# Will this change to a Trainium2 kernel pass its check?

The kernel runs 3 model parts in a row (tinystar, lstm, stablelm) on the 8 cores of one Trainium2 chip. It is written with Tile and Bass and kept as a source tree under src/, which a build step joins into one file. The check builds it, runs it in the instruction-level simulator with the race detector on, and compares the outputs with a reference. The source before the change passes.

## The change

~~~diff
--- /dev/null
+++ b/src/common/moves.py
@@ -0,0 +1,16 @@
+from src.common.types import P
+def turn(s, c, out, tiles, rows=slice(0, P)):
+    n, at = rows.stop - rows.start, 0
+    for t in tiles:
+        cols = t.shape[-1]
+        last = s.lanes.nc.tensor.transpose(out[0:cols, at:at + n], t, c.ident[rows, rows])
+        at += n
+    return s.pe.mark(last)
+def copy(s, lane, out, in_):
+    nc = s.lanes.nc
+    return lane.mark((nc.scalar.copy if lane is s.act else nc.vector.tensor_copy)(out, in_))
+def copy_after(s, lane, out, in_, *counts):
+    for other, n in counts:
+        lane.wait(other, n)
+    return copy(s, lane, out, in_)
+
--- a/src/common/norm.py
+++ b/src/common/norm.py
@@ -1,5 +1,6 @@
 from contextlib import nullcontext
-from src.common.types import P, Act, Alu
+from src.common import moves
+from src.common.types import Act, Alu
 def stats(s, chunks, p, eps):
     for i, x in enumerate(chunks):
         s.dve.mark(s.lanes.nc.vector.bn_stats(p.st[:, i, :], x))
@@ -19,9 +20,7 @@
 def turn(s, c, bank, ps, tiles, ready):
     s.claim(s.pe, bank)
     s.pe.wait(s.dve, ready)
-    for n, t in enumerate(tiles):
-        last = s.lanes.nc.tensor.transpose(ps[:, n * P:(n + 1) * P], t, c.ident[:])
-    return s.pe.mark(last)
+    return moves.turn(s, c, ps, tiles)
 def scale(s, lane, out, ps, gain, bias):
     nc = s.lanes.nc
     if lane is s.dve:
--- a/src/common/vectors.py
+++ /dev/null
@@ -1,8 +0,0 @@
-from src.common.types import BF16, F32, P
-def columns(nc, ident, rows, out, ps, dmas):
-    n = rows.shape[0]
-    for first, view in dmas:
-        nc.sync.dma_start(out=rows[first:first + view.shape[0], :], in_=view)
-    nc.tensor.transpose(ps[:, 0:n], rows[:], ident[0:n, 0:n])
-    nc.vector.tensor_copy(out[:], ps[:, 0:n])
-
--- a/src/duet.py
+++ b/src/duet.py
@@ -40,14 +40,14 @@
     def pieces(self):
         low, high = (0, 1), (2, 3)
         return (
-            (self.pump(3), self.second_drive, self.own_inputs(0), self.by_step(2), self.by_step(3), self.drive(1, low), self.turn(3)),
-            (self.pump(3), self.own_inputs(1), self.drive(1, high), self.turn(6)),
-            (self.pump(3), self.project(0), self.first_rows, self.by_step(4), self.by_step(5), self.drive(2, low)),
-            (self.pump(3), self.own_inputs(2), self.drive(2, high), self.statistics, self.turn(5)),
-            (self.pump(3), self.by_step(6), self.by_step(7), self.drive(3, low), self.turned),
-            (self.pump(3), self.own_inputs(3), self.drive(3, high), self.qkv(0), self.turn(3)),
-            (self.pump(3), self.project(1), self.qkv(1)),
-            (self.pump(3), self.project(2), self.qkv(2), self.rotate),
+            (self.pump(2), self.second_drive, self.own_inputs(0), self.by_step(2), self.by_step(3), self.drive(1, low), self.turn(3)),
+            (self.pump(2), self.own_inputs(1), self.drive(1, high), self.turn(6)),
+            (self.pump(2), self.project(0), self.first_rows, self.by_step(4), self.by_step(5), self.drive(2, low)),
+            (self.pump(2), self.own_inputs(2), self.drive(2, high), self.statistics, self.turn(5)),
+            (self.pump(2), self.by_step(6), self.by_step(7), self.drive(3, low), self.turned),
+            (self.pump(2), self.own_inputs(3), self.drive(3, high), self.qkv(0), self.turn(3)),
+            (self.pump(2), self.project(1), self.qkv(1)),
+            (self.pump(2), self.project(2), self.qkv(2), self.rotate),
         )
     def sends(self):
         ls, sl, gather = self.ls, self.sl, self.exchange.gather
--- a/src/lstm/cell.py
+++ b/src/lstm/cell.py
@@ -1,3 +1,4 @@
+from src.common import moves
 from src.common.types import P, Act, Alu
 from src.lstm.config import CELL, FORGET, FT, IN, KT, OUT, PER, PITCH, SEQS
 def gates_of(arena, i):
@@ -9,8 +10,7 @@
 def by_step(s, lane, p, i, t):
     src = p.xt[2 * i + t]
     view = src[:].rearrange("p r (f b) -> p f b r", f=FT)
-    do = {s.dve: s.lanes.nc.vector.tensor_copy, s.act: s.lanes.nc.scalar.copy, s.pool: s.lanes.nc.gpsimd.tensor_copy}[lane]
-    n = lane.mark(do(p.xs[i][:, t].rearrange("p f (b r) -> p f b r", r=8), view))
+    n = moves.copy(s, lane, p.xs[i][:, t].rearrange("p f (b r) -> p f b r", r=8), view)
     s.done(lane, p.xs[i], src)
     return n
 def drive(s, arena, c, p, i, quarters, steps=(0, 1)):
--- a/src/lstm/project.py
+++ b/src/lstm/project.py
@@ -1,4 +1,5 @@
 import concourse.bass as bass
+from src.common import moves
 from src.common.types import P, Alu
 from src.lstm.config import FT, KT, SEQS
 def own_columns(s, c, p, i, lane):
@@ -16,22 +17,17 @@
                                                   p.xown[:, 2 * i:2 * i + 2, :].rearrange("p t b -> p (t b)"), Alu.add, Alu.add))
     s.pe.wait(s.dve, n)
     ps = arena.bank16(bank)[0:SEQS, 0:2 * P]
-    for t in range(2):
-        last = nc.tensor.transpose(ps[:, t * P:(t + 1) * P], p.yt[:, t, :], c.ident[:])
-    n = s.pe.mark(last)
-    s.act.wait(s.pe, n)
-    s.give(bank, s.act, s.act.mark(nc.scalar.copy(p.y1[i][:].rearrange("p t u -> p (t u)"), ps)))
+    n = moves.turn(s, c, ps, [p.yt[:, t, :] for t in range(2)])
+    s.give(bank, s.act, moves.copy_after(s, s.act, p.y1[i][:].rearrange("p t u -> p (t u)"), ps, (s.pe, n)))
     s.done(s.pe, p.w_own, p.state[i], p.yt, c.ident, arena.pairs[bank // 2])
     s.done(s.dve, p.yt, p.b_own, p.xown, arena.pairs[bank // 2])
     s.hand(s.act, p.y1[i])
     s.done(s.act, arena.pairs[bank // 2])
 def first_rows(s, arena, c, p, bank):
-    nc = s.lanes.nc
     ps = arena.bank16(bank)[:, 0:P]
     s.claim(s.pe, bank)
-    n = s.pe.mark(nc.tensor.transpose(ps, p.yt[:].rearrange("p t b -> p (t b)")[:, 0:P], c.ident[:]))
-    s.dve.wait(s.pe, n)
-    s.give(bank, s.dve, s.dve.mark(nc.vector.tensor_copy(p.first[:], ps)))
+    n = moves.turn(s, c, ps, [p.yt[:].rearrange("p t b -> p (t b)")[:, 0:P]])
+    s.give(bank, s.dve, moves.copy_after(s, s.dve, p.first[:], ps, (s.pe, n)))
     s.done(s.pe, p.yt)
     s.hand(s.dve, p.first)
 
--- a/src/lstm/start.py
+++ b/src/lstm/start.py
@@ -1,25 +1,21 @@
+from src.common import moves
 from src.common.order import Section
 from src.common.types import P
 from src.lstm import cell
 from src.lstm.config import EARLY, FIRST_I, FT, KT, PER, SEQS
 def turned(lanes, arena, c, p, x, exchange):
-    nc = lanes.nc
     half = FT // 2 * P
     with Section(lanes, "handover") as s:
-        ready = [s.act.mark(nc.scalar.copy(p.y0[:, 0:half], x[0][:])), s.dve.mark(nc.vector.tensor_copy(p.y0[:, half:], x[1][:]))]
+        ready = [moves.copy(s, s.act, p.y0[:, 0:half], x[0][:]), moves.copy(s, s.dve, p.y0[:, half:], x[1][:])]
         s.done(s.act, x[0])
         s.done(s.dve, x[1])
         for h, lane in enumerate((s.act, s.dve)):
             s.pe.wait(lane, ready[h])
-            ps = arena.bank16(6 + h)
-            for f in range(FT // 2):
-                at = (3 * h + f) * P
-                last = nc.tensor.transpose(ps[:, f * P:(f + 1) * P], p.y0[:, at:at + P], c.ident[:])
-            n = s.pe.mark(last)
+            n = moves.turn(s, c, arena.bank16(6 + h), [p.y0[:, (3 * h + f) * P:(3 * h + f + 1) * P] for f in range(FT // 2)])
             lane.wait(s.pe, n)
-        for h, (lane, do) in enumerate(((s.act, nc.scalar.copy), (s.dve, nc.vector.tensor_copy))):
+        for h, lane in enumerate((s.act, s.dve)):
             src = arena.bank16(6 + h)[:, 0:half].rearrange("p (f i) -> p f i", i=P)[:, :, FIRST_I:].rearrange("p f (s b) -> p f s b", b=PER)
-            lane.mark(do(p.xsend[:].rearrange("p s f b -> p f s b")[:, 3 * h:3 * h + 3], src))
+            moves.copy(s, lane, p.xsend[:].rearrange("p s f b -> p f s b")[:, 3 * h:3 * h + 3], src)
             s.done(lane, p.xsend)
         s.done(s.act, p.y0, arena.pairs[3])
         s.done(s.dve, p.y0, arena.pairs[3])
@@ -32,17 +28,13 @@
     nc = lanes.nc
     with Section(lanes, "start_state") as s:
         ps = arena.bank16(4)
-        for k in range(KT):
-            last = nc.tensor.transpose(ps[:, k * SEQS:(k + 1) * SEQS], p.h0[k // 4][:, k % 4 * P:(k % 4 + 1) * P], c.ident[0:SEQS, 0:SEQS])
-        n = s.pe.mark(last)
-        s.dve.wait(s.pe, n)
-        s.dve.mark(nc.vector.tensor_copy(p.h0t[:].rearrange("p k b -> p (k b)"), ps[:, 0:KT * SEQS]))
+        n = moves.turn(s, c, ps, [p.h0[k // 4][:, k % 4 * P:(k % 4 + 1) * P] for k in range(KT)], slice(0, SEQS))
+        moves.copy_after(s, s.dve, p.h0t[:].rearrange("p k b -> p (k b)"), ps[:, 0:KT * SEQS], (s.pe, n))
         ps = arena.bank16(5)
         nc.tensor.transpose(ps[:, 0:SEQS], p.c0[:], c.ident[0:SEQS, 0:SEQS])
         n = s.pe.mark(nc.tensor.transpose(ps[:, SEQS:SEQS + 1], p.b_row[:], c.ident[0:1, 0:1]))
-        s.act.wait(s.pe, n)
-        s.act.mark(nc.scalar.copy(p.cell[0][:], ps[:, 0:SEQS]))
-        s.act.mark(nc.scalar.copy(p.b_own[:], ps[:, SEQS:SEQS + 1]))
+        moves.copy_after(s, s.act, p.cell[0][:], ps[:, 0:SEQS], (s.pe, n))
+        moves.copy(s, s.act, p.b_own[:], ps[:, SEQS:SEQS + 1])
         cell.fold(s, p)
         s.done(s.pe, *p.h0, p.c0, p.b_row, c.ident, arena.pairs[2])
         s.done(s.dve, p.h0t, arena.pairs[2])
--- a/src/schedule.py
+++ b/src/schedule.py
@@ -20,16 +20,15 @@
     halves = stablelm_load.cache(sl.keys, ins["stablelm_k_past"], 2)
     keys = [halves[i:i + 2] for i in range(0, len(halves), 2)]
     values = stablelm_load.cache(sl.values, ins["stablelm_v_past"], 2)
-    halves, w_o = stablelm_load.weights(ins, sl)
+    w_q, w_k, w_v, w_o = stablelm_load.weights(ins, sl)
     slots = ts.slots.tensors
     for load in values[12:14]:
         load.over(sl.w[2])
     w_back, w_in, h0a, h0b, c0, *rest = lstm_load.loads(ins, c, ls)
-    start = [c0.over(slots[6]), *rest, h0a.over(slots[0]), h0b.over(slots[1])]
-    duet = [*keys[5], halves[0], *keys[6], halves[1], *keys[7], *halves[2:]]
+    start = [c0.over(slots[6]), *rest, w_v.over(slots[6]), h0a.over(slots[0]), w_q.over(slots[0]), h0b.over(slots[1]), w_k.over(slots[1])]
     wkv, w_q1, w_o1 = second[:3]
     return [*first, wkv, *keys[0], w_q1, w_o1, *keys[1], *second[3:9], w_back, w_in, *keys[2], *keys[3], *second[9:], *keys[4], *start,
-            *duet, *values, w_o]
+            *(half for pair in keys[5:] for half in pair), *values, w_o]
 def run(tc, ins, outs):
     nc = tc.nc
     arena, lanes = Arena(nc), Lanes(tc)
@@ -38,7 +37,7 @@
     c = Consts(lanes, arena)
     stream = Stream(lanes)
     stream.add(all_loads(ins, c, ts, ls, sl))
-    keys = Keys(lanes, arena, c, sl)
+    keys = Keys(arena, c, sl)
     buffers = [*(t[:] for t in (*ts.kvall, *ls.xt, *ls.state, sl.x, *sl.mixall, sl.y2all)), *outputs.buffers()]
     vectors = lanes.dma("sl_vectors")
     with Exchange(tc, SENDS, buffers) as exchange:
--- a/src/stablelm/attend.py
+++ b/src/stablelm/attend.py
@@ -1,3 +1,4 @@
+from src.common import moves
 from src.common.types import P, Act, Alu, Axis
 from src.stablelm.config import CHUNK, E, GROUPS, HEADS, OWN, PER, SCALE
 from src.stablelm.heads import regroup
@@ -27,10 +28,9 @@
         s, nc, p = self.s, self.nc, self.p
         src = self.arena.bank(g).rearrange("p (b r h s) -> p h r s b", r=2, h=HEADS, s=2)
         out = p.quarters[:, g, :].rearrange("p (r s b) -> p r s b", r=2, s=2)
-        for h, (lane, do) in enumerate(((s.act, nc.scalar.copy), (s.dve, nc.vector.tensor_copy)) * 2):
+        for h, lane in enumerate((s.act, s.dve, s.act, s.dve)):
             rows = slice(h * PER, (h + 1) * PER)
-            lane.wait(s.pe, self.scored[g])
-            lane.mark(do(out[rows], src[rows, h]))
+            moves.copy_after(s, lane, out[rows], src[rows, h], (s.pe, self.scored[g]))
             s.done(lane, p.quarters, self.arena.pairs[g // 2])
         s.dve.wait(s.act, s.act.n)
         s.dve.wait_self()
@@ -64,12 +64,11 @@
         src = p.back[:, g, :].rearrange("p (r s b) -> p r s b", r=2, s=2)
         out = p.px[g][:].rearrange("p r (h s) b -> p h r s b", s=2)
         for h in range(HEADS):
-            lane, do = (s.dve, nc.vector.tensor_copy) if h == 1 else (s.act, nc.scalar.copy)
+            lane = s.dve if h == 1 else s.act
             rows = slice(h * PER, (h + 1) * PER)
             if h == 0:
                 lane.wait(s.dve, s.dve.n)
-            n = lane.mark(do(out[rows, h], src[rows]))
-            self.spreads.setdefault(g, {})[lane] = n
+            self.spreads.setdefault(g, {})[lane] = moves.copy(s, lane, out[rows, h], src[rows])
         s.done(s.act, p.turned, p.stat, p.weights, p.back, p.px[g])
         s.done(s.dve, p.turned, p.stat, p.weights, p.back, p.px[g])
     def mix(self, g):
@@ -87,13 +86,12 @@
         self.mixed[g] = s.pe.mark(last)
         s.done(s.pe, p.px[g], self.arena.pairs[2 + g // 2], *p.values[2 * g:2 * g + 2])
     def take(self, g):
-        s, nc, p = self.s, self.nc, self.p
+        s, p = self.s, self.p
         src = self.arena.bank(4 + g)[:, 0:8 * PER].rearrange("p (b h s) -> p s h b", h=HEADS, s=2)
         counts = []
-        for t, (lane, do) in enumerate(((s.act, nc.scalar.copy), (s.dve, nc.vector.tensor_copy))):
-            lane.wait(s.pe, self.mixed[g])
+        for t, lane in enumerate((s.act, s.dve)):
             rows = slice(t * E, (t + 1) * E)
-            counts.append((lane, lane.mark(do(p.m1[rows, :, g * PER:(g + 1) * PER], src[rows, t]))))
+            counts.append((lane, moves.copy_after(s, lane, p.m1[rows, :, g * PER:(g + 1) * PER], src[rows, t], (s.pe, self.mixed[g]))))
             s.done(lane, p.m1, self.arena.pairs[2 + g // 2])
         self.taken[g] = counts
     def new_weights(self, half):
@@ -118,11 +116,8 @@
         n = s.dve.mark(nc.vector.tensor_tensor(p.mixb[rows, :], p.mix32[rows, :], ps, Alu.add))
         s.pe.wait(s.dve, n)
         out = self.arena.bank16(2 + half)[:, 0:P]
-        for u in range(2):
-            last = nc.tensor.transpose(out[:, u * 64:(u + 1) * 64], p.mixb[rows, u * P:(u + 1) * P], self.c.ident[rows, rows])
-        n = s.pe.mark(last)
-        s.dve.wait(s.pe, n)
-        s.dve.mark(nc.vector.tensor_copy(p.mixt[half][:].rearrange("p u b -> p (u b)"), out))
+        n = moves.turn(s, self.c, out, [p.mixb[rows, u * P:(u + 1) * P] for u in range(2)], rows)
+        moves.copy_after(s, s.dve, p.mixt[half][:].rearrange("p u b -> p (u b)"), out, (s.pe, n))
         s.done(s.pe, p.m1, p.stack, p.mixb, self.c.ident, *self.arena.pairs[0:2])
         s.hand(s.dve, p.mixt[half])
         s.done(s.dve, p.mix32, p.mixb, p.stat, p.qkv, *self.arena.pairs[0:2])
--- a/src/stablelm/heads.py
+++ b/src/stablelm/heads.py
@@ -1,4 +1,4 @@
-from src.common import norm
+from src.common import moves, norm
 from src.common.types import P, Act, Alu, Axis
 from src.stablelm.config import BATCH, E, EPS, GROUPS, HALF, HEADS, KT, OWN, PER, ROT
 def halves(p):
@@ -29,9 +29,8 @@
         nc.tensor.matmul(ps, lhsT=p.ht[:, k, :], rhs=p.w[n][:, k, :], start=k == 0, stop=False)
     k = s.pe.mark(nc.tensor.matmul(ps, lhsT=c.ones[:, 0:P], rhs=p.bias[:, cols], start=False, stop=True))
     s.give(p.w[n].name, s.pe, k)
-    lane, do = (s.dve, nc.vector.tensor_copy) if n % 2 else (s.act, nc.scalar.copy)
-    lane.wait(s.pe, k)
-    s.give(bank, lane, lane.mark(do(p.qkv[:, cols], ps)))
+    lane = s.dve if n % 2 else s.act
+    s.give(bank, lane, moves.copy_after(s, lane, p.qkv[:, cols], ps, (s.pe, k)))
     s.done(s.pe, p.ht, p.w[n], p.bias, c.ones, arena.pairs[3])
     s.done(lane, p.qkv, arena.pairs[3])
 def rotate(s, p):
@@ -51,7 +50,7 @@
     s.dve.mark(nc.vector.tensor_reduce(p.stat[:, 7, :], k.rearrange("p (h e) -> p h e", e=E), axis=Axis.X, op=Alu.add))
     s.act.wait(s.dve, n)
     for t in range(2):
-        s.act.mark(nc.scalar.copy(p.qd[:, :, t * E:(t + 1) * E], q.rearrange("p (h e) -> p h e", e=E)))
+        moves.copy(s, s.act, p.qd[:, :, t * E:(t + 1) * E], q.rearrange("p (h e) -> p h e", e=E))
     s.done(s.dve, p.qkv, p.rot, p.cs, p.stat)
     s.done(s.act, p.qkv, p.qd)
 def regroup(s, p, ps, values, out, picks, rows=slice(0, P)):
@@ -63,27 +62,23 @@
     k = s.dve.mark(nc.vector.tensor_tensor(spread, wide, p.place[:].unsqueeze(1).to_broadcast([P, cols, PER]), Alu.mult))
     s.pe.wait(s.dve, k)
     k = s.pe.mark(nc.tensor.matmul(ps[rows, 0:GROUPS], lhsT=p.conv[:, picks, 0:n], rhs=p.quarter[:], start=True, stop=True))
-    s.dve.wait(s.pe, k)
-    k = s.dve.mark(nc.vector.tensor_copy(out[rows], ps[rows, 0:GROUPS]))
+    k = moves.copy_after(s, s.dve, out[rows], ps[rows, 0:GROUPS], (s.pe, k))
     s.done(s.pe, p.conv, p.quarter)
     s.done(s.dve, p.conv, p.place, p.stat)
     return k
 def spread(s, arena, c, p):
     nc = s.lanes.nc
     n = s.dve.mark(nc.vector.memset(p.qx[:], 0.0))
-    for u, (lane, do) in enumerate(((s.dve, nc.vector.tensor_copy), (s.act, nc.scalar.copy))):
+    for u, lane in enumerate((s.dve, s.act)):
         ps = arena.bank16(6 + u)
         s.claim(s.pe, 6 + u)
-        for i in range(2):
-            last = nc.tensor.transpose(ps[:, i * P:(i + 1) * P], p.qd[:, 2 * u + i, :], c.ident[:])
-        k = s.pe.mark(last)
-        lane.wait(s.pe, k)
+        lane.wait(s.pe, moves.turn(s, c, ps, [p.qd[:, 2 * u + i, :] for i in range(2)]))
         lane.wait(s.dve, n)
         src = ps[:, 0:2 * P].rearrange("p (h b) -> p h b", b=BATCH)
         out = p.qx[:].rearrange("p (h s) b -> p s h b", s=2)
         for t in range(2):
             rows = slice(t * E, (t + 1) * E)
-            lane.mark(do(out[rows, t, 2 * u:2 * u + 2], src[rows]))
+            moves.copy(s, lane, out[rows, t, 2 * u:2 * u + 2], src[rows])
         s.give(6 + u, lane)
         s.done(lane, p.qx, arena.pairs[3])
     s.claim(s.pe, 6)
--- a/src/stablelm/keys.py
+++ b/src/stablelm/keys.py
@@ -1,14 +1,15 @@
+from src.common import moves
 from src.common.types import P
 from src.stablelm.config import CHUNK
 BLOCK = 4
 class Keys:
-    def __init__(self, lanes, arena, c, p):
-        self.nc, self.arena, self.c, self.p = lanes.nc, arena, c, p
+    def __init__(self, arena, c, p):
+        self.arena, self.c, self.p = arena, c, p
         self.next, self.section, self.copied = 0, None, {}
     def turn(self, s, n, lanes=None):
         if self.section is not s:
             self.section, self.copied = s, {}
-        nc, lanes = self.nc, lanes or (s.dve, s.act)
+        lanes = lanes or (s.dve, s.act)
         for q in range(self.next, self.next + n):
             at, ps = q * BLOCK % CHUNK, self.arena.bank16(4 + q % 2)
             tensor = self.p.keys[q * BLOCK // CHUNK]
@@ -18,11 +19,8 @@
             s.claim(s.pe, 4 + q % 2)
             if q - 2 in self.copied:
                 s.pe.wait(*self.copied[q - 2])
-            for i in range(8):
-                last = nc.tensor.transpose(ps[:, i * P:(i + 1) * P], block[:, i * P:(i + 1) * P], self.c.ident[:])
-            k = s.pe.mark(last)
-            lane.wait(s.pe, k)
-            self.copied[q] = (lane, lane.mark((nc.scalar.copy if lane is s.act else nc.vector.tensor_copy)(block, ps)))
+            k = moves.turn(s, self.c, ps, [block[:, i * P:(i + 1) * P] for i in range(8)])
+            self.copied[q] = (lane, moves.copy_after(s, lane, block, ps, (s.pe, k)))
             s.give(4 + q % 2, *self.copied[q])
             s.give(("turned", tensor.name), *self.copied[q])
             s.done(s.pe, tensor, self.c.ident, self.arena.pairs[2])
--- a/src/stablelm/load.py
+++ b/src/stablelm/load.py
@@ -35,9 +35,7 @@
     return [Load(t, (t[:, k * n:(k + 1) * n, :], view(CHUNK * i + k * n)), run=512) for i, t in enumerate(tensors) for k in range(parts)]
 def weights(ins, p):
     view = lambda name: ins["stablelm_w_" + name].rearrange("(k p) n -> p k n", p=P)
-    n = KT // 2
-    halves = [Load(t, (t[:, h * n:(h + 1) * n, :], view(name)[:, h * n:(h + 1) * n, :])) for t, name in zip(p.w, "qkv") for h in range(2)]
-    return halves, Load(p.w_o, (p.w_o[:], view("o")))
+    return [Load(t, (t[:], view(name))) for t, name in zip((*p.w, p.w_o), "qkvo")]
 def own_input(s, c, p, lane):
     src = p.x[:].rearrange("b (q r) n -> b q (r n)", r=2)[:, bass.ds(c.pid % 4, 1), :]
     s.load(lane, p.xown[:], src.rearrange("b q n -> b (q n)"), p.xown, p.x)
--- a/src/tinystar/attend.py
+++ b/src/tinystar/attend.py
@@ -1,3 +1,4 @@
+from src.common import moves
 from src.common.order import Section
 from src.common.types import P, Act, Alu, Axis
 from src.common.warm import warm
@@ -11,23 +12,20 @@
         self.order = [(g, m) for g in range(GROUPS) for m in PASS]
         self.chunks = []
     def keys(self):
-        s, nc, p, kvall = self.s, self.nc, self.p, self.p.kvall[self.l]
+        s, p, kvall = self.s, self.p, self.p.kvall[self.l]
         by_tile = lambda rows: kvall[rows].rearrange("p r (j i) -> p j r i", i=16)
         out = lambda t, rows, j: t[rows, j:j + 4, :].rearrange("p j (r i) -> p j r i", i=16)
         low, high = slice(0, E), slice(E, P)
         for t, rows in ((p.kt, low), (p.vrow, high)):
             for j in (0, 4):
-                n = s.act.mark(nc.scalar.copy(out(t, rows, j), by_tile(rows)[:, j:j + 4]))
+                n = moves.copy(s, s.act, out(t, rows, j), by_tile(rows)[:, j:j + 4])
             if t is p.kt:
                 self.keyed = n
         s.done(s.act, p.kt, p.vrow, kvall)
         s.pe.wait(s.act, n)
         ps = self.arena.bank16(7)
-        for j in range(JT):
-            last = nc.tensor.transpose(ps[:, j * E:(j + 1) * E], p.vrow[high, j, :], self.c.ident[high, high])
-        n = s.pe.mark(last)
-        s.act.wait(s.pe, n)
-        self.valued = s.act.mark(nc.scalar.copy(p.vt[:], ps[:, 0:JT * E].rearrange("p (j e) -> p j e", e=E)))
+        n = moves.turn(s, self.c, ps, [p.vrow[high, j, :] for j in range(JT)], high)
+        self.valued = moves.copy_after(s, s.act, p.vt[:], ps[:, 0:JT * E].rearrange("p (j e) -> p j e", e=E), (s.pe, n))
     def score(self, n):
         s, nc, p, (g, m) = self.s, self.nc, self.p, self.order[n]
         if n >= 2:
@@ -58,9 +56,7 @@
         for m in range(4):
             last = nc.tensor.matmul(ps[:, m * P:(m + 1) * P], lhsT=p.top[:, 4 * g + m:4 * g + m + 1], rhs=self.c.ident[:], start=m == 0,
                                     stop=m == 3, skip_group_check=True)
-        n = s.pe.mark(last)
-        s.dve.wait(s.pe, n)
-        self.based[g] = s.dve.mark(nc.vector.tensor_copy(p.qt[E:E + 1, g, :], ps))
+        self.based[g] = moves.copy_after(s, s.dve, p.qt[E:E + 1, g, :], ps, (s.pe, s.pe.mark(last)))
         self.chunks.append((s.dve, self.based[g]))
     def turn(self, g, j):
         s, nc, p = self.s, self.nc, self.p
@@ -113,10 +109,7 @@
         for m in range(4):
             last = nc.tensor.matmul(ps[E:P, m * P:(m + 1) * P], lhsT=p.ones[:], rhs=p.diag[:, m, :], start=m == 0, stop=m == 3, skip_group_check=True)
         self.rowed[g] = s.pe.mark(last)
-        s.act.wait(s.pe, self.rowed[g])
-        if g:
-            s.act.wait(s.dve, self.ended[g - 1])
-        s.dve.wait(s.act, s.act.mark(nc.scalar.copy(p.wide[:], ps[E:P, :])))
+        s.dve.wait(s.act, moves.copy_after(s, s.act, p.wide[:], ps[E:P, :], (s.pe, self.rowed[g]), (s.dve, self.ended.get(g - 1, 0))))
         view = lambda t: t.rearrange("p (m h i) -> p h m i", h=PER, i=ROWS)
         heads = [upper(4 * g + h) for h in range(PER)]
         for u in sorted({u for u, _ in heads}):
--- a/src/tinystar/layers.py
+++ b/src/tinystar/layers.py
@@ -14,5 +14,5 @@
             between()
         else:
             before_last()
-        ffn.run(lanes, arena, c, p, l, keys, stream, ((1, 8), (1, 9))[l])
+        ffn.run(lanes, arena, c, p, l, keys, stream, ((1, 8), (1, 12))[l])
 
--- a/src/tinystar/out.py
+++ /dev/null
@@ -1,14 +0,0 @@
-from src.common.order import Section
-from src.common.types import BF16, P
-from src.tinystar.config import D, HALF
-class Out:
-    def __init__(self, nc, arena):
-        self.every = nc.dram_tensor("ts_out_every", [P, 8, D], BF16)
-def round_tokens(lanes, p, y0):
-    nc = lanes.nc
-    with Section(lanes, "round") as s:
-        s.act.mark(nc.scalar.copy(y0[:, 0:HALF], p.x[0][:]))
-        s.dve.mark(nc.vector.tensor_copy(y0[:, HALF:D], p.x[1][:]))
-        s.done(s.act, p.x[0], y0)
-        s.done(s.dve, p.x[1], y0)
-
--- a/src/tinystar/start.py
+++ b/src/tinystar/start.py
@@ -1,4 +1,4 @@
-from src.common import norm
+from src.common import moves, norm
 from src.common.order import Section
 from src.common.types import F32, P, Alu
 from src.tinystar import load
@@ -19,11 +19,8 @@
     n = s.dve.mark(nc.vector.tensor_scalar(p.mask[:], gap[:], 1.0, -NEG, Alu.subtract, Alu.mult))
     s.pe.wait(s.dve, n)
     ps = arena.bank16(6)[:, 0:2 * P]
-    for j in range(2):
-        last = nc.tensor.transpose(ps[:, j * P:(j + 1) * P], p.mask[:, j * P:(j + 1) * P], c.ident[:])
-    n = s.pe.mark(last)
-    s.act.wait(s.pe, n)
-    s.act.mark(nc.scalar.copy(p.maskt[:].rearrange("p j n -> p (j n)"), ps))
+    n = moves.turn(s, c, ps, [p.mask[:, j * P:(j + 1) * P] for j in range(2)])
+    moves.copy_after(s, s.act, p.maskt[:].rearrange("p j n -> p (j n)"), ps, (s.pe, n))
     s.done(s.dve, gap, p.mask, c.core)
     s.done(s.act, p.maskt, arena.pairs[3])
     s.done(s.pe, arena.pairs[3])
@@ -39,7 +36,7 @@
         load.vectors(s, ins, p, 0, vectors[0])
         s.dve.wait(tokens, tokens.n)
         for h in range(2):
-            s.dve.mark(nc.vector.tensor_copy(p.x[h][:], p.xn[:, h * HALF:(h + 1) * HALF]))
+            moves.copy(s, s.dve, p.x[h][:], p.xn[:, h * HALF:(h + 1) * HALF])
         s.dve.wait_self()
         norm.stats(s, [x[:] for x in p.x], p, EPS)
         s.done(s.dve, p.xn, *p.x)
~~~

## Review

The diff reorders the load list in all_loads of src/schedule.py, places w_q, w_k and w_v over slots, and lowers pump(3) to pump(2). This look asks how schedule.py builds the list and which tensors the over calls name.

~~~text
$ cat -n src/schedule.py | sed -n '1,75p'
1	from src.common.arena import Arena
2	from src.common.consts import Consts
3	from src.common.exchange import Exchange
4	from src.common.order import Lanes, Section
5	from src.common.stream import Stream
6	from src.duet import Duet
7	from src.outputs import Outputs
8	from src.lstm import load as lstm_load
9	from src.lstm.config import STEPS
10	from src.lstm.plan import Plan as LstmPlan
11	from src.stablelm import load as stablelm_load
12	from src.stablelm.keys import Keys
13	from src.stablelm.plan import Plan as StablelmPlan
14	from src.tinystar import layers as tinystar
15	from src.tinystar import load as tinystar_load
16	from src.tinystar.plan import Plan as TinystarPlan
17	SENDS = 2 + STEPS + STEPS + 1 + 1 + STEPS // 2 + 2 + 1
18	def all_loads(ins, c, ts, ls, sl):
19	    first, second = tinystar_load.loads(ins, ts, 0), tinystar_load.loads(ins, ts, 1)
20	    halves = stablelm_load.cache(sl.keys, ins["stablelm_k_past"], 2)
21	    keys = [halves[i:i + 2] for i in range(0, len(halves), 2)]
22	    values = stablelm_load.cache(sl.values, ins["stablelm_v_past"], 2)
23	    halves, w_o = stablelm_load.weights(ins, sl)
24	    slots = ts.slots.tensors
25	    for load in values[12:14]:
26	        load.over(sl.w[2])
27	    w_back, w_in, h0a, h0b, c0, *rest = lstm_load.loads(ins, c, ls)
28	    start = [c0.over(slots[6]), *rest, h0a.over(slots[0]), h0b.over(slots[1])]
29	    duet = [*keys[5], halves[0], *keys[6], halves[1], *keys[7], *halves[2:]]
30	    wkv, w_q1, w_o1 = second[:3]
31	    return [*first, wkv, *keys[0], w_q1, w_o1, *keys[1], *second[3:9], w_back, w_in, *keys[2], *keys[3], *second[9:], *keys[4], *start,
32	            *duet, *values, w_o]
33	def run(tc, ins, outs):
34	    nc = tc.nc
35	    arena, lanes = Arena(nc), Lanes(tc)
36	    ts, ls, sl = TinystarPlan(arena), LstmPlan(arena), StablelmPlan(arena)
37	    outputs = Outputs(nc, outs)
38	    c = Consts(lanes, arena)
39	    stream = Stream(lanes)
40	    stream.add(all_loads(ins, c, ts, ls, sl))
41	    keys = Keys(lanes, arena, c, sl)
42	    buffers = [*(t[:] for t in (*ts.kvall, *ls.xt, *ls.state, sl.x, *sl.mixall, sl.y2all)), *outputs.buffers()]
43	    vectors = lanes.dma("sl_vectors")
44	    with Exchange(tc, SENDS, buffers) as exchange:
45	        def between():
46	            with Section(lanes, "sl_small") as s:
47	                stablelm_load.small(s, ins, sl, vectors)
48	        def before_last():
49	            with Section(lanes, "sl_columns") as s:
50	                stablelm_load.columns(s, arena, c, sl, 4)
51	        tinystar.run(lanes, arena, c, ts, stream, exchange, ins, between, before_last, keys)
52	        Duet(lanes, arena, c, ls, sl, keys, stream, exchange).run(ts.x, outputs)
53	    nc.sync.dma_start(out=outs[2][:, :], in_=sl.y2all[:].rearrange("b r n -> b (r n)"))
~~~

The lines show Stream(lanes) fed one ordered list by stream.add, with over calls naming slots[0], slots[1], slots[6] and sl.w[2]. The file src/common/stream.py is imported at line 5. This look asks how loads are issued and what pump counts.

~~~text
$ cat -n src/common/stream.py | sed -n '1,70p'
1	RING = 10
2	class Load:
3	    def __init__(self, tensor, *copies, run=None):
4	        self.tensor, self.copies, self.names, self.run = tensor, copies, [tensor.name], run
5	    def over(self, *tensors):
6	        self.names += [t.name for t in tensors]
7	        return self
8	class Slots:
9	    def __init__(self, tensors):
10	        self.tensors, self.put, self.got = tensors, 0, 0
11	    def free(self, s, *tensors):
12	        s.hand(s.pe, *tensors)
13	        for t in tensors:
14	            s.give(t.name, s.pe)
15	    def load(self, view):
16	        self.put += 1
17	        t = self.tensors[(self.put - 1) % len(self.tensors)]
18	        return Load(t, (t[:], view), run=1536)
19	    def halves(self, low, high):
20	        load = self.load(low)
21	        half = load.tensor.shape[0] // 2
22	        return Load(load.tensor, (load.tensor[0:half], low), (load.tensor[half:], high), run=1536)
23	    def take(self):
24	        self.got += 1
25	        return self.tensors[(self.got - 1) % len(self.tensors)]
26	class Stream:
27	    def __init__(self, lanes):
28	        self.lanes = lanes
29	        self.rings = [lanes.dma(f"ring{i}") for i in range(RING)]
30	        self.loads, self.sent = [], 0
31	    def add(self, loads):
32	        self.loads += loads
33	    def pump(self, s, n=1):
34	        for load in self.loads[self.sent:self.sent + n]:
35	            lane = self.rings[self.sent % RING]
36	            s.sp.wait(lane, lane.n)
37	            s.claim(s.sp, *load.names)
38	            for out, in_ in load.copies:
39	                s.load(lane, out, in_, run=load.run)
40	            s.hand(lane, load.tensor)
41	            s.arrivals.setdefault(load.tensor.name, []).append((lane, lane.n))
42	            self.sent += 1
~~~

stream.py lines 34 to 42 issue each load on a ring chosen by sent modulo 10, claim the load's names on s.sp and append to s.arrivals. The imports name Section in src/common/order.py. This look asks where claim, give and arrivals are defined, and each place that pumps the stream.

~~~text
$ grep -rnE 'def (claim|give|hand|done|load|need|mark|wait|wait_self|dma|__enter__|__exit__)\b|arrivals|pump\(|\.free\(|\.take\(' src
src/duet.py:13:    def pump(self, n):
src/duet.py:14:        return lambda s: self.stream.pump(s, n)
src/duet.py:43:            (self.pump(3), self.second_drive, self.own_inputs(0), self.by_step(2), self.by_step(3), self.drive(1, low), self.turn(3)),
src/duet.py:44:            (self.pump(3), self.own_inputs(1), self.drive(1, high), self.turn(6)),
src/duet.py:45:            (self.pump(3), self.project(0), self.first_rows, self.by_step(4), self.by_step(5), self.drive(2, low)),
src/duet.py:46:            (self.pump(3), self.own_inputs(2), self.drive(2, high), self.statistics, self.turn(5)),
src/duet.py:47:            (self.pump(3), self.by_step(6), self.by_step(7), self.drive(3, low), self.turned),
src/duet.py:48:            (self.pump(3), self.own_inputs(3), self.drive(3, high), self.qkv(0), self.turn(3)),
src/duet.py:49:            (self.pump(3), self.project(1), self.qkv(1)),
src/duet.py:50:            (self.pump(3), self.project(2), self.qkv(2), self.rotate),
src/duet.py:72:            self.stream.pump(s, len(self.stream.loads) - self.stream.sent)
src/duet.py:100:            d.take(0)
src/duet.py:101:            d.take(1)
src/duet.py:104:            d.take(2)
src/duet.py:105:            d.take(3)
src/tinystar/start.py:32:    gap = arena.region("act", skip=36 * 1024).take("gap", [P, 2 * P], F32)
src/tinystar/start.py:38:        stream.pump(s, 2)
src/tinystar/project.py:49:    p.slots.free(s, w)
src/tinystar/project.py:62:        queries(s, arena, p, l, p.slots.take(), tiles)
src/tinystar/plan.py:7:        self.x = [act.take(f"ts_x{h}", [P, D // 2], F32) for h in range(2)]
src/tinystar/plan.py:8:        self.kvall = [act.take("ts_kvall0", [P, 8, P], BF16)]
src/tinystar/plan.py:9:        self.wkv = [act.take("ts_wkv0", [P, KT, P], BF16)]
src/tinystar/plan.py:11:        self.kvall.append(act.take("ts_kvall1", [P, 8, P], BF16))
src/tinystar/plan.py:12:        self.wkv.append(act.take("ts_wkv1", [P, KT, P], BF16))
src/tinystar/plan.py:13:        self.xn = act.take("ts_xn", [P, D], BF16)
src/tinystar/plan.py:14:        self.ht = act.take("ts_ht", [P, KT, P], BF16)
src/tinystar/plan.py:15:        self.qt = act.take("ts_qt", [P, GROUPS, 512], BF16)
src/tinystar/plan.py:16:        self.kt = act.take("ts_kt", [P, JT, P], BF16)
src/tinystar/plan.py:17:        self.kv = act.take("ts_kv", [P, P], BF16)
src/tinystar/plan.py:18:        self.vrow = act.take("ts_vrow", [P, JT, P], BF16)
src/tinystar/plan.py:19:        self.vt = act.take("ts_vt", [P, JT, E], BF16)
src/tinystar/plan.py:20:        self.st = act.take("ts_st", [P, 2, 6], F32)
src/tinystar/plan.py:21:        self.mv = act.take("ts_mv", [P, 2], F32)
src/tinystar/plan.py:22:        self.rstd = act.take("ts_rstd", [P, 1], F32)
src/tinystar/plan.py:23:        self.top = act.take("ts_top", [P, 12], BF16)
src/tinystar/plan.py:24:        self.pt = [act.take(f"ts_pt{i}", [P, 512], BF16) for i in range(4)]
src/tinystar/plan.py:25:        self.ones = act.take("ts_ones", [P, E], BF16)
src/tinystar/plan.py:26:        self.inv = act.take("ts_inv", [P, 4], F32)
src/tinystar/plan.py:27:        self.diag = act.take("ts_diag", [P, 4, P], BF16)
src/tinystar/plan.py:28:        self.wide = act.take("ts_wide", [E, 512], F32)
(143 lines in all)
~~~

That list shows the pump calls in duet.py lines 43 to 50 and 72 and tinystar/start.py line 38, but it was cut at 40 of 143 lines, so claim, give and arrivals were not shown. This look at order.py, imported at schedule.py line 4, asks how those are defined and what a claim waits for.

~~~text
$ cat -n src/common/order.py | sed -n '1,80p'
1	class Lane:
2	    def __init__(self, engine, sem):
3	        self.engine, self.sem, self.n, self.seen = engine, sem, 0, {}
4	    def mark(self, inst, by=1):
5	        inst.then_inc(self.sem, by)
6	        self.n += by
7	        return self.n
8	    def wait(self, other, n):
9	        if n > self.seen.get(other, 0):
10	            self.engine.wait_ge(other.sem, n)
11	            self.seen[other] = n
12	    def wait_self(self):
13	        self.wait(self, self.n)
14	class Lanes:
15	    def __init__(self, tc):
16	        nc = tc.nc
17	        self.tc, self.nc = tc, nc
18	        self.pe = Lane(nc.tensor, tc.alloc_semaphore("lane_pe"))
19	        self.act = Lane(nc.scalar, tc.alloc_semaphore("lane_act"))
20	        self.dve = Lane(nc.vector, tc.alloc_semaphore("lane_dve"))
21	        self.pool = Lane(nc.gpsimd, tc.alloc_semaphore("lane_pool"))
22	        self.sp = Lane(nc.sync, None)
23	        self.dmas = []
24	    def dma(self, name):
25	        lane = Lane(None, self.tc.alloc_semaphore(name))
26	        self.dmas.append(lane)
27	        return lane
28	class Section:
29	    def __init__(self, lanes, name):
30	        self.lanes, self.name, self.keys, self.credits, self.arrivals = lanes, name, {}, {}, {}
31	        self.ends, self.hands = {}, []
32	        self.pe, self.act, self.dve, self.pool, self.sp = lanes.pe, lanes.act, lanes.dve, lanes.pool, lanes.sp
33	    def _all(self):
34	        return [self.pe, self.act, self.dve, self.pool, self.sp, *self.lanes.dmas]
35	    def __enter__(self):
36	        for lane in self._all():
37	            lane.n, lane.seen = 0, {}
38	        self.guard = self.lanes.tc.tile_critical(name=self.name, done=self.keys)
39	        self.guard.__enter__()
40	        return self
41	    def done(self, lane, *tensors):
42	        self.ends.setdefault(lane, {}).update((t.name, t) for t in tensors)
43	    def hand(self, lane, *tensors, skip=0):
44	        self.hands.append((lane, lane.n + skip, tensors))
45	    def give(self, what, lane, n=None):
46	        self.credits.setdefault(what, []).append((lane, lane.n if n is None else n))
47	    def claim(self, lane, *what):
48	        for one in what:
49	            for other, n in self.credits.pop(one, ()):
50	                lane.wait(other, n)
51	    def arrived(self, lane, tensor):
52	        for dma, n in self.arrivals.get(tensor.name, ()):
53	            lane.wait(dma, n)
54	    def load(self, lane, out, in_, *tensors, engine=None, run=None):
55	        cap = {"max_dma_last_dim": run} if run else {}
56	        n = lane.mark((engine or self.lanes.nc.sync).dma_start(out=out, in_=in_, **cap), 16)
57	        if tensors:
58	            self.done(lane, *tensors)
59	        return n
60	    def __exit__(self, *args):
61	        if args[0] is None:
62	            for lane, n, tensors in self.hands:
63	                self.keys.setdefault((lane.sem, min(n, lane.n)), []).extend(t[:] for t in tensors)
64	            for lane in self._all():
65	                if lane.n:
66	                    self.keys.setdefault((lane.sem, lane.n), []).extend(t[:] for t in self.ends.get(lane, {}).values())
67	        return self.guard.__exit__(*args)
~~~

order.py lines 45 to 50 show that claim pops the credits of the same Section under each exact name and waits for them; missing credits wait for nothing, and lines 37 and 30 reset counts per Section. The diff raises layer 1's (1, 9) to (1, 12) for ffn.run in src/tinystar/layers.py. This look asks when ffn.run pumps and frees slots.

~~~text
$ cat -n src/tinystar/ffn.py | sed -n '1,80p'
1	from src.common import norm
2	from src.common.order import Section
3	from src.common.types import P, Act, Alu
4	from src.common.warm import warm
5	from src.tinystar.config import B_M, B_UP, D, EPS, FFN, G_M, HALF, KT
6	from src.tinystar.project import normed
7	UP_BANKS = (4, 5, 0, 1, 4, 5)
8	def residual(s, arena, c, p, l, lhs, weights, row, ready):
9	    nc, n = s.lanes.nc, 6 * len(weights)
10	    for h in range(2):
11	        cols, out = slice(h * HALF, (h + 1) * HALF), arena.bank(2 + h)[:, 0:HALF]
12	        for k in range(n):
13	            ready(k)
14	            s.arrived(s.pe, weights[k // 6])
15	            nc.tensor.matmul(out, lhsT=lhs[:, k, :], rhs=weights[k // 6][:, k % 6, cols], start=k == 0, stop=False)
16	        bias = p.rows[l][:, row + cols.start:row + cols.stop]
17	        m = s.pe.mark(nc.tensor.matmul(out, lhsT=c.ones[:, 0:P], rhs=bias, start=False, stop=True))
18	        s.dve.wait(s.pe, m)
19	        s.dve.mark(nc.vector.tensor_tensor(p.x[h][:], p.x[h][:], out, Alu.add))
20	        s.dve.wait_self()
21	        s.dve.mark(nc.vector.bn_stats(p.st[:, h, :], p.x[h][:]))
22	def up(s, arena, p, l, weights, tiles):
23	    nc, groups = s.lanes.nc, []
24	    for g, bank in enumerate(UP_BANKS):
25	        s.claim(s.pe, bank)
26	        if g >= 4:
27	            s.pe.wait(s.act, groups[g - 4])
28	        for i in range(4):
29	            t = 4 * g + i
30	            w = weights[t // 6][:, :, t % 6::6]
31	            for k in range(KT):
32	                s.pe.wait(*tiles[k])
33	                last = nc.tensor.matmul(arena.bank(bank)[:, i * P:(i + 1) * P], lhsT=w[:, k, :], rhs=p.ht[:, k, :], start=k == 0, stop=k == KT - 1)
34	            if i == 3 or t % 6 == 5:
35	                n = s.pe.mark(last)
36	            if t % 6 == 5:
37	                p.slots.free(s, weights[t // 6])
38	        s.act.wait(s.pe, n)
39	        for i in range(4):
40	            t = 4 * g + i
41	            n = s.act.mark(nc.scalar.activation(p.hid[:, t, :], arena.bank(bank)[:, i * P:(i + 1) * P], Act.Gelu_apprx_tanh,
42	                                                bias=p.vec[l][:, B_UP + t:B_UP + t + 1]))
43	        groups.append(n)
44	    return groups
45	def run(lanes, arena, c, p, l, cached, stream, loads):
46	    pairs = arena.pairs
47	    with Section(lanes, f"out{l}") as s:
48	        w_o = p.slots.take()
49	        residual(s, arena, c, p, l, p.mix, [w_o], 0, lambda k: None)
50	        warm(s, arena, 0, c.ident[:], w_o[:, 0, 0:512], 0 if l else 7)
51	        p.slots.free(s, w_o)
52	        stream.pump(s, loads[0])
53	        norm.finish_stats(s, p, EPS)
54	        s.done(s.pe, p.mix, p.rows[l], c.ones, pairs[1], *(() if l else (c.ident,)))
55	        s.done(s.dve, pairs[1], *p.x)
56	    norm.power(lanes, c, p)
57	    with Section(lanes, f"ffn{l}") as s:
58	        if l:
59	            cached.turn(s, 3, (s.act,))
60	        tiles = normed(s, arena, c, p, l, G_M, B_M)
61	        s.done(s.dve, p.mv, p.xn)
62	        ups = [p.slots.take() for _ in range(4)]
63	        groups = up(s, arena, p, l, ups, tiles)
64	        s.done(s.pe, p.ht, p.xn, pairs[0], pairs[2], pairs[3])
65	        s.done(s.act, p.ht, p.hid, p.vec[l], pairs[0], pairs[2], pairs[3])
66	        stream.pump(s, loads[1])
67	        downs = [p.slots.take() for _ in range(4)]
68	        residual(s, arena, c, p, l, p.hid, downs, D, lambda k: s.pe.wait(s.act, groups[k // 4]))
69	        p.slots.free(s, *downs)
70	        s.done(s.pe, p.hid, p.rows[l], pairs[1], c.ident, c.ones)
71	        norm.finish_stats(s, p, EPS)
72	        s.done(s.dve, p.ht, p.vec[l], pairs[1], pairs[3], *p.x)
~~~

ffn.py line 66 pumps before the four downs are taken at 67 and freed at 69, so a load pumped there finds no credit from the downs, while up slots are freed at 37. Hazards: w_q, w_k, w_v overlapping down slots, hid, ht or LSTM tensors. This look asks where sl.w lies in src/stablelm/plan.py, imported in schedule.py line 13.

~~~text
$ cat -n src/stablelm/plan.py | sed -n '1,70p'
1	from src.common.types import BF16, F32, P
2	from src.stablelm.config import BATCH, CHUNK, GROUPS, HALF, HEADS, KT, OWN, PER, ROT, RUN
3	KB = 1024
4	VALUES = (("ring", 18 * KB), ("ring", 27 * KB), ("ring", 36 * KB), ("ring", 45 * KB), ("raw", 0), ("ring", 0), ("ring", 54 * KB), ("raw", 8 * KB))
5	class Plan:
6	    def __init__(self, arena):
7	        const = arena.region("const", skip=14 * KB + 512)
8	        self.rows = const.take("sl_rows", [2 * KT, P], BF16)
9	        self.vec = const.take("sl_vec", [P, 2 * KT], F32)
10	        self.bias = const.take("sl_bias", [1, 3 * OWN], BF16)
11	        self.cs16 = const.take("sl_cs16", [P, 4, ROT], BF16)
12	        self.cs = const.take("sl_cs", [P, 4, ROT], F32)
13	        self.stack = const.take("sl_stack", [P, OWN // HEADS], BF16)
14	        self.place = const.take("sl_place", [P, PER], F32)
15	        self.quarter = const.take("sl_quarter", [P, GROUPS], F32)
16	        self.w = [arena.region("ring", skip=skip * KB).take(f"sl_w{n}", [P, KT, OWN], BF16) for n, skip in (("q", 0), ("k", 9), ("v", 54))]
17	        self.w_o = arena.region("ring", skip=9 * KB).take("sl_w_o", [P, KT, OWN], BF16)
18	        keys = arena.region("keys")
19	        self.keys = [keys.take(f"sl_k{i}", [P, CHUNK, RUN], BF16) for i in range(BATCH // CHUNK)]
20	        self.values = [arena.region(name, skip=skip).take(f"sl_v{i}", [P, CHUNK, RUN], BF16) for i, (name, skip) in enumerate(VALUES)]
21	        early = arena.region("act")
22	        self.x = early.take("sl_x", [P, 8, P], BF16)
23	        self.xown = early.take("sl_xown", [P, OWN], BF16)
24	        self.st = early.take("sl_st", [P, 2, 6], F32)
25	        self.mv = early.take("sl_mv", [P, 2], F32)
26	        self.rstd = early.take("sl_rstd", [P, 1], F32)
27	        self.stat = early.take("sl_stat", [P, 8, GROUPS], F32)
28	        early = arena.region("act", skip=3 * KB)
29	        self.qkv = early.take("sl_qkv", [P, 3 * OWN], F32)
30	        self.rot = early.take("sl_rot", [P, 2, 8 * 2 * ROT], F32)
31	        self.qd = early.take("sl_qd", [P, HEADS, P], BF16)
32	        self.qx = early.take("sl_qx", [P, 8, BATCH], BF16)
33	        self.xn = arena.region("act", skip=43904).take("sl_xn", [P, HALF], BF16)
34	        late = arena.region("act", skip=12 * KB)
35	        self.quarters = late.take("sl_quarters", [P, GROUPS, P], F32)
36	        self.turned = late.take("sl_turned", [P, GROUPS, P], F32)
37	        self.back = late.take("sl_back", [P, GROUPS, P], BF16)
38	        self.weights = late.take("sl_weights", [P, GROUPS, P], BF16)
39	        self.px = [late.take(f"sl_px{g}", [P, 2, 8, PER], BF16) for g in range(GROUPS)]
40	        self.y2all = late.take("sl_y2all", [P, 8, OWN], BF16)
41	        self.ht = arena.region("act", skip=26112).take("sl_ht", [P, KT, P], BF16)
42	        late = arena.region("act", skip=26112)
43	        self.m1 = late.take("sl_m1", [P, HEADS, P], BF16)
44	        self.mix32 = late.take("sl_mix32", [P, OWN], F32)
45	        self.mixb = late.take("sl_mixb", [P, OWN], BF16)
46	        self.mixt = [late.take(f"sl_mixt{i}", [P, 2, P // 2], BF16) for i in range(2)]
47	        self.y2 = late.take("sl_y2", [P, OWN], BF16)
48	        self.conv = late.take("sl_conv", [P, 2, P], F32)
49	        self.mixall = [late.take(f"sl_mixall{i}", [P, 8, 2, P // 2], BF16) for i in range(2)]
~~~

The diff moves the sl.w loads in between the LSTM start loads, and all_loads in schedule.py line 28 places c0, h0a and h0b over slots[6], slots[0] and slots[1]. This look asks where src/lstm/plan.py, imported at schedule.py line 10, places those tensors and which offsets they share.

~~~text
$ cat -n src/lstm/plan.py | sed -n '1,60p'
1	from src.common.types import BF16, F32, P
2	from src.lstm.config import FT, HID, KT, PER, SEQS, STEPS
3	class Plan:
4	    def __init__(self, arena):
5	        early = arena.region("act", skip=3072)
6	        self.xt = [early.take(f"ls_xt{n}", [P, 8, FT * PER], BF16) for n in range(STEPS)]
7	        act = arena.region("act", skip=12 * 1024)
8	        self.state = [act.take(f"ls_state{i}", [P, 2, KT, SEQS], BF16) for i in range(4)]
9	        self.h0t = act.take("ls_h0t", [P, KT, SEQS], BF16)
10	        self.xs = [act.take(f"ls_xs{i}", [P, 2, FT, SEQS], BF16) for i in range(4)]
11	        self.xown = act.take("ls_xown", [P, STEPS, SEQS], BF16)
12	        self.send = [act.take(f"ls_send{i}", [P, SEQS], BF16) for i in range(2)]
13	        self.cell = [act.take(f"ls_cell{i}", [P, SEQS], F32) for i in range(2)]
14	        self.gate = act.take("ls_gate", [P, 4, SEQS], F32)
15	        self.prod = act.take("ls_prod", [P, 2, SEQS], F32)
16	        self.xsend = act.take("ls_xsend", [P, STEPS, FT, PER], BF16)
17	        self.yt = act.take("ls_yt", [P, 2, SEQS], BF16)
18	        self.y1 = [act.take(f"ls_y1{i}", [SEQS, 2, P], BF16) for i in range(4)]
19	        self.y0 = arena.region("act", skip=46080).take("y0", [P, FT * P], BF16)
20	        const = arena.region("const", skip=11 * 1024)
21	        self.w_own = const.take("ls_w_own", [P, KT, P], BF16)
22	        self.b_in = const.take("ls_b_in", [1, 4 * P], BF16)
23	        self.b_own = const.take("ls_b_own", [P, 1], F32)
24	        raw = arena.region("raw")
25	        self.w_in = raw.take("ls_w_in", [P, KT, 4 * P], BF16)
26	        self.w_back = raw.take("ls_w_back", [P, KT, 4 * P], BF16)
27	        self.h0 = [arena.region("ring", skip=(8 + 9 * i) * 1024).take(f"ls_h0{i}", [SEQS, HID // 2], BF16) for i in range(2)]
28	        late = arena.region("ring", skip=62 * 1024)
29	        self.c0 = late.take("ls_c0", [SEQS, P], BF16)
30	        self.b_row = late.take("ls_b_row", [1, P], BF16)
31	        self.first = late.take("ls_first", [P, P], BF16)
~~~

stablelm/plan.py line 16 puts w_q, w_k, w_v at ring 0, 9 and 54 KB and lstm/plan.py lines 27 and 28 put h0 at ring 8 and 17 KB and c0 at 62 KB. Still open: moves.copy has no gpsimd branch, and values go over weights. This look at src/duet.py, from the diff, asks which lanes by_step gets and where sections begin.

~~~text
$ cat -n src/duet.py | sed -n '1,80p'
1	from src.common import norm
2	from src.common.order import Section
3	from src.common.types import Act
4	from src.lstm import cell, project, start, steps
5	from src.stablelm import attend, heads, load, output
6	class Duet:
7	    def __init__(self, lanes, arena, c, ls, sl, keys, stream, exchange):
8	        self.lanes, self.arena, self.c, self.ls, self.sl, self.stream, self.exchange = lanes, arena, c, ls, sl, stream, exchange
9	        self.keys = keys
10	        self.own = [lanes.dma(f"own{i}") for i in range(5)]
11	    def turn(self, n):
12	        return lambda s: self.keys.turn(s, n)
13	    def pump(self, n):
14	        return lambda s: self.stream.pump(s, n)
15	    def drive(self, i, quarters, step=(0, 1)):
16	        return lambda s: cell.drive(s, self.arena, self.c, self.ls, i, quarters, step)
17	    def second_drive(self, s):
18	        s.pe.wait(s.dve, s.dve.n)
19	        self.drive(0, range(4), (1,))(s)
20	    def by_step(self, n):
21	        return lambda s: s.give(("inputs", n // 2), s.dve, cell.by_step(s, s.dve, self.ls, n // 2, n % 2))
22	    def own_inputs(self, i):
23	        def piece(s):
24	            s.sp.wait(s.dve, s.dve.n)
25	            project.own_columns(s, self.c, self.ls, i, self.own[i])
26	        return piece
27	    def project(self, i):
28	        return lambda s: project.pair(s, self.arena, self.c, self.ls, i, 7)
29	    def first_rows(self, s):
30	        project.first_rows(s, self.arena, self.c, self.ls, 6)
31	    def statistics(self, s):
32	        heads.statistics(s, self.sl)
33	        load.own_input(s, self.c, self.sl, self.own[4])
34	    def turned(self, s):
35	        heads.turned(s, self.arena, self.c, self.sl)
36	    def qkv(self, part):
37	        return lambda s: heads.project(s, self.arena, self.c, self.sl, part)
38	    def rotate(self, s):
39	        heads.rotate(s, self.sl)
40	    def pieces(self):
41	        low, high = (0, 1), (2, 3)
42	        return (
43	            (self.pump(3), self.second_drive, self.own_inputs(0), self.by_step(2), self.by_step(3), self.drive(1, low), self.turn(3)),
44	            (self.pump(3), self.own_inputs(1), self.drive(1, high), self.turn(6)),
45	            (self.pump(3), self.project(0), self.first_rows, self.by_step(4), self.by_step(5), self.drive(2, low)),
46	            (self.pump(3), self.own_inputs(2), self.drive(2, high), self.statistics, self.turn(5)),
47	            (self.pump(3), self.by_step(6), self.by_step(7), self.drive(3, low), self.turned),
48	            (self.pump(3), self.own_inputs(3), self.drive(3, high), self.qkv(0), self.turn(3)),
49	            (self.pump(3), self.project(1), self.qkv(1)),
50	            (self.pump(3), self.project(2), self.qkv(2), self.rotate),
51	        )
52	    def sends(self):
53	        ls, sl, gather = self.ls, self.sl, self.exchange.gather
54	        inputs = lambda n: lambda: start.send_inputs(ls, self.exchange, n)
55	        rows = lambda i: lambda: self.outputs.rows(self.exchange, ls, i)
56	        tokens = lambda: self.outputs.tokens(self.exchange, ls)
57	        return ((inputs(4),), (inputs(5),), (lambda: gather(sl.x[:], ls.first[:]), inputs(6)), (inputs(7),), (rows(0),), (), (rows(1),),
58	                (rows(2), tokens))
59	    def run(self, x, outputs):
60	        self.outputs = outputs
61	        lanes, arena, c, ls, sl = self.lanes, self.arena, self.c, self.ls, self.sl
62	        start.turned(lanes, arena, c, ls, x, self.exchange)
63	        start.start_state(lanes, arena, c, ls)
64	        for n, (pieces, sends) in enumerate(zip(self.pieces(), self.sends())):
65	            steps.run(lanes, arena, c, ls, n, self.exchange, self.turn(5), pieces, sends)
66	            if n == 3:
67	                norm.power(lanes, c, sl, self.exchange.cc.last_trigger)
68	        with Section(lanes, "last_rows") as s:
69	            s.act.mark(lanes.nc.scalar.activation(c.spark[:], c.minus_half[:], Act.Exp))
70	            s.done(s.act, c.spark, c.minus_half)
71	            heads.spread(s, self.arena, self.c, self.sl)
72	            self.stream.pump(s, len(self.stream.loads) - self.stream.sent)
73	            self.project(3)(s)
74	        outputs.rows(self.exchange, ls, 3)
75	        outputs.store_tokens()
76	        outputs.store_rows()
77	        self.decode()
78	        for half in range(2):
79	            self.exchange.gather(sl.mixall[half][:].rearrange("p r u b -> p r (u b)"), sl.mixt[half][:].rearrange("p u b -> p (u b)"))
80	        for half in range(2):
~~~

duet.py line 21 gives by_step only s.dve there; lines 65 and 68 to 72 show the pieces handed to steps.run and a separate last_rows section. This look over src asks which other callers pass by_step a lane, what else lies in ring or raw, what type ended is, whether deleted modules are imported, and what pumps remain.

~~~text
$ grep -rnE 'region\("(ring|raw)|region\(name|Slots\(|slots = |\bended\b|by_step\(|common.vectors|vectors import|round_tokens|tinystar.out|tinystar import|\.pump\(s|(^|[ ,(])(KT|OWN|CHUNK|RUN|FT|BATCH|HID|D|EPS|HEADS|GROUPS|SEQS|PER)(, [A-Z]+)* = [^l]*$' src
src/duet.py:14:        return lambda s: self.stream.pump(s, n)
src/duet.py:20:    def by_step(self, n):
src/duet.py:21:        return lambda s: s.give(("inputs", n // 2), s.dve, cell.by_step(s, s.dve, self.ls, n // 2, n % 2))
src/duet.py:43:            (self.pump(3), self.second_drive, self.own_inputs(0), self.by_step(2), self.by_step(3), self.drive(1, low), self.turn(3)),
src/duet.py:45:            (self.pump(3), self.project(0), self.first_rows, self.by_step(4), self.by_step(5), self.drive(2, low)),
src/duet.py:47:            (self.pump(3), self.by_step(6), self.by_step(7), self.drive(3, low), self.turned),
src/duet.py:72:            self.stream.pump(s, len(self.stream.loads) - self.stream.sent)
src/tinystar/layers.py:1:from src.tinystar import attend, ffn, project, start
src/tinystar/config.py:2:TOKENS, D, HEADS, E, FFN = 1024, 768, 12, 64, 3072
src/tinystar/config.py:3:KT = D // 128
src/tinystar/config.py:4:EPS = 1e-5
src/tinystar/config.py:9:GROUPS, PER = 3, 4
src/tinystar/start.py:4:from src.tinystar import load
src/tinystar/start.py:38:        stream.pump(s, 2)
src/tinystar/plan.py:40:        ring = arena.region("ring")
src/tinystar/plan.py:41:        self.slots = Slots([ring.take(f"ts_w{i}", [P, 6, D], BF16) for i in range(7)])
src/tinystar/ffn.py:52:        stream.pump(s, loads[0])
src/tinystar/ffn.py:66:        stream.pump(s, loads[1])
src/tinystar/attend.py:10:        self.rowed, self.inverted, self.ended = {}, {}, {}
src/tinystar/attend.py:89:                s.pe.wait(s.dve, self.ended[g - 2])
src/tinystar/attend.py:118:            s.act.wait(s.dve, self.ended[g - 1])
src/tinystar/attend.py:128:        self.ended[g] = s.dve.n
src/tinystar/attend.py:140:        stream.pump(s, loads)
src/tinystar/out.py:7:def round_tokens(lanes, p, y0):
src/schedule.py:14:from src.tinystar import layers as tinystar
src/schedule.py:15:from src.tinystar import load as tinystar_load
src/schedule.py:24:    slots = ts.slots.tensors
src/common/consts.py:12:        scratch = arena.region("ring")
src/lstm/config.py:1:STEPS, SEQS, HID = 8, 96, 1024
src/lstm/config.py:2:KT = HID // 128
src/lstm/config.py:3:FT = 6
src/lstm/config.py:4:FIRST_I, PER = 32, 12
src/lstm/cell.py:9:def by_step(s, lane, p, i, t):
src/lstm/plan.py:24:        raw = arena.region("raw")
src/lstm/plan.py:27:        self.h0 = [arena.region("ring", skip=(8 + 9 * i) * 1024).take(f"ls_h0{i}", [SEQS, HID // 2], BF16) for i in range(2)]
src/lstm/plan.py:28:        late = arena.region("ring", skip=62 * 1024)
src/lstm/steps.py:10:            ready, _ = (cell.by_step(s, s.dve, p, 0, k) for k in range(2))
src/stablelm/config.py:1:BATCH, D, HEADS, E, PAST = 128, 2048, 4, 64, 128
src/stablelm/config.py:3:KT = D // 128
src/stablelm/config.py:4:OWN = HEADS * E
(47 lines in all)
~~~

That list, cut at 40 of 47, shows by_step called with s.dve at duet.py 21 and steps.py 10, ended a dict, seven 9 KB slots at tinystar/plan.py 41, and no import of the deleted modules. Still open: which slots layer 1's ups hold. This look asks for takes, slot loads and pump arguments.

~~~text
$ grep -rnE 'slots\.(take|load|halves|free)|def loads|ffn\.run|attend\.(run|Attend)|project\.run|\bmoves\b|Keys\(|load\.weights|def weights|return \[|RUN, |RUN =|CHUNK, |OWN, |stream, |(low|high)\)|wkv\[l\]|w_back|w_own|b_row|b_in\b' src
src/duet.py:7:    def __init__(self, lanes, arena, c, ls, sl, keys, stream, exchange):
src/duet.py:8:        self.lanes, self.arena, self.c, self.ls, self.sl, self.stream, self.exchange = lanes, arena, c, ls, sl, stream, exchange
src/duet.py:43:            (self.pump(3), self.second_drive, self.own_inputs(0), self.by_step(2), self.by_step(3), self.drive(1, low), self.turn(3)),
src/duet.py:44:            (self.pump(3), self.own_inputs(1), self.drive(1, high), self.turn(6)),
src/duet.py:45:            (self.pump(3), self.project(0), self.first_rows, self.by_step(4), self.by_step(5), self.drive(2, low)),
src/duet.py:46:            (self.pump(3), self.own_inputs(2), self.drive(2, high), self.statistics, self.turn(5)),
src/duet.py:47:            (self.pump(3), self.by_step(6), self.by_step(7), self.drive(3, low), self.turned),
src/duet.py:48:            (self.pump(3), self.own_inputs(3), self.drive(3, high), self.qkv(0), self.turn(3)),
src/outputs.py:10:        return [self.y0[:, :, :], *(t[:, :, :] for t in self.y1)]
src/tinystar/layers.py:3:def run(lanes, arena, c, p, stream, exchange, ins, between, before_last, keys):
src/tinystar/layers.py:4:    gap, vectors = start.run(lanes, arena, c, p, stream, ins)
src/tinystar/layers.py:6:        project.run(lanes, arena, c, p, l, keys)
src/tinystar/layers.py:10:        attend.run(lanes, arena, c, p, l, stream, (7, 12)[l])
src/tinystar/layers.py:17:        ffn.run(lanes, arena, c, p, l, keys, stream, ((1, 8), (1, 9))[l])
src/tinystar/start.py:30:def run(lanes, arena, c, p, stream, ins):
src/tinystar/project.py:26:    n = chain(s, out, lambda k: p.wkv[l][:, k, :], p, tiles)
src/tinystar/project.py:31:    s.done(s.pe, p.wkv[l], arena.pairs[0])
src/tinystar/project.py:49:    p.slots.free(s, w)
src/tinystar/project.py:62:        queries(s, arena, p, l, p.slots.take(), tiles)
src/tinystar/ffn.py:37:                p.slots.free(s, weights[t // 6])
src/tinystar/ffn.py:45:def run(lanes, arena, c, p, l, cached, stream, loads):
src/tinystar/ffn.py:48:        w_o = p.slots.take()
src/tinystar/ffn.py:51:        p.slots.free(s, w_o)
src/tinystar/ffn.py:62:        ups = [p.slots.take() for _ in range(4)]
src/tinystar/ffn.py:67:        downs = [p.slots.take() for _ in range(4)]
src/tinystar/ffn.py:69:        p.slots.free(s, *downs)
src/tinystar/attend.py:18:        for t, rows in ((p.kt, low), (p.vrow, high)):
src/tinystar/attend.py:135:def run(lanes, arena, c, p, l, stream, loads):
src/tinystar/load.py:10:    return Load(p.wkv[l], (p.wkv[l][:, :, 0:E], view("tinystar_w_k")), (p.wkv[l][:, :, E:P], view("tinystar_w_v")))
src/tinystar/load.py:42:    loads = [p.slots.load(view("tinystar_w_q")), p.slots.halves(w_o[0], w_o[1])]
src/tinystar/load.py:43:    return loads + [p.slots.load(up[:, :, b * D:(b + 1) * D]) for b in range(4)] + [p.slots.load(down[b]) for b in range(4)]
src/tinystar/load.py:44:def loads(ins, p, l):
src/tinystar/load.py:45:    return [key_value_weights(ins, p, l), *blocks(ins, p, l)]
src/schedule.py:23:    halves, w_o = stablelm_load.weights(ins, sl)
src/schedule.py:27:    w_back, w_in, h0a, h0b, c0, *rest = lstm_load.loads(ins, c, ls)
src/schedule.py:31:    return [*first, wkv, *keys[0], w_q1, w_o1, *keys[1], *second[3:9], w_back, w_in, *keys[2], *keys[3], *second[9:], *keys[4], *start,
src/schedule.py:41:    keys = Keys(lanes, arena, c, sl)
src/schedule.py:51:        tinystar.run(lanes, arena, c, ts, stream, exchange, ins, between, before_last, keys)
src/schedule.py:52:        Duet(lanes, arena, c, ls, sl, keys, stream, exchange).run(ts.x, outputs)
src/common/stream.py:19:    def halves(self, low, high):
(77 lines in all)
~~~

Layers.py lines 10 and 17, start.py line 38 and load.py lines 42 to 45 fix the counts: 2+7+1+8+12+1=31 loads precede ffn1's pump. Layer 1's ups are takes 12 to 15, slots 5, 6, 0, 1. The diff drops nc in lstm/start.py's turned; this look asks whether unshown lines still use it.

~~~text
$ cat -n src/lstm/start.py | sed -n '1,60p'
1	from src.common.order import Section
2	from src.common.types import P
3	from src.lstm import cell
4	from src.lstm.config import EARLY, FIRST_I, FT, KT, PER, SEQS
5	def turned(lanes, arena, c, p, x, exchange):
6	    nc = lanes.nc
7	    half = FT // 2 * P
8	    with Section(lanes, "handover") as s:
9	        ready = [s.act.mark(nc.scalar.copy(p.y0[:, 0:half], x[0][:])), s.dve.mark(nc.vector.tensor_copy(p.y0[:, half:], x[1][:]))]
10	        s.done(s.act, x[0])
11	        s.done(s.dve, x[1])
12	        for h, lane in enumerate((s.act, s.dve)):
13	            s.pe.wait(lane, ready[h])
14	            ps = arena.bank16(6 + h)
15	            for f in range(FT // 2):
16	                at = (3 * h + f) * P
17	                last = nc.tensor.transpose(ps[:, f * P:(f + 1) * P], p.y0[:, at:at + P], c.ident[:])
18	            n = s.pe.mark(last)
19	            lane.wait(s.pe, n)
20	        for h, (lane, do) in enumerate(((s.act, nc.scalar.copy), (s.dve, nc.vector.tensor_copy))):
21	            src = arena.bank16(6 + h)[:, 0:half].rearrange("p (f i) -> p f i", i=P)[:, :, FIRST_I:].rearrange("p f (s b) -> p f s b", b=PER)
22	            lane.mark(do(p.xsend[:].rearrange("p s f b -> p f s b")[:, 3 * h:3 * h + 3], src))
23	            s.done(lane, p.xsend)
24	        s.done(s.act, p.y0, arena.pairs[3])
25	        s.done(s.dve, p.y0, arena.pairs[3])
26	        s.done(s.pe, p.y0, c.ident, arena.pairs[3])
27	    for n in range(EARLY):
28	        send_inputs(p, exchange, n, hold=n == 1)
29	def send_inputs(p, exchange, n, hold=False):
30	    exchange.gather(p.xt[n][:], p.xsend[:, n].rearrange("p f b -> p (f b)"), hold=hold)
31	def start_state(lanes, arena, c, p):
32	    nc = lanes.nc
33	    with Section(lanes, "start_state") as s:
34	        ps = arena.bank16(4)
35	        for k in range(KT):
36	            last = nc.tensor.transpose(ps[:, k * SEQS:(k + 1) * SEQS], p.h0[k // 4][:, k % 4 * P:(k % 4 + 1) * P], c.ident[0:SEQS, 0:SEQS])
37	        n = s.pe.mark(last)
38	        s.dve.wait(s.pe, n)
39	        s.dve.mark(nc.vector.tensor_copy(p.h0t[:].rearrange("p k b -> p (k b)"), ps[:, 0:KT * SEQS]))
40	        ps = arena.bank16(5)
41	        nc.tensor.transpose(ps[:, 0:SEQS], p.c0[:], c.ident[0:SEQS, 0:SEQS])
42	        n = s.pe.mark(nc.tensor.transpose(ps[:, SEQS:SEQS + 1], p.b_row[:], c.ident[0:1, 0:1]))
43	        s.act.wait(s.pe, n)
44	        s.act.mark(nc.scalar.copy(p.cell[0][:], ps[:, 0:SEQS]))
45	        s.act.mark(nc.scalar.copy(p.b_own[:], ps[:, SEQS:SEQS + 1]))
46	        cell.fold(s, p)
47	        s.done(s.pe, *p.h0, p.c0, p.b_row, c.ident, arena.pairs[2])
48	        s.done(s.dve, p.h0t, arena.pairs[2])
49	        s.done(s.act, p.cell[0], p.b_own, arena.pairs[2])
~~~

start.py lines 6 to 28 show no use of nc in turned outside the rewritten lines, and the transposes at lines 36, 41 and 42 read h0, c0 and b_row, with c.ident. Still open: the diff drops P from the import in src/common/norm.py and derives widths from t.shape. This look asks whether norm.py uses P elsewhere.

~~~text
$ cat -n src/common/norm.py | sed -n '1,60p'
1	from contextlib import nullcontext
2	from src.common.types import P, Act, Alu
3	def stats(s, chunks, p, eps):
4	    for i, x in enumerate(chunks):
5	        s.dve.mark(s.lanes.nc.vector.bn_stats(p.st[:, i, :], x))
6	    finish_stats(s, p, eps)
7	def finish_stats(s, p, eps):
8	    nc = s.lanes.nc
9	    s.dve.wait_self()
10	    s.dve.mark(nc.vector.bn_aggr(p.mv[:], p.st[:]))
11	    s.dve.wait_self()
12	    s.dve.mark(nc.vector.tensor_scalar(p.rstd[:], p.mv[:, 1:2], eps, None, Alu.add))
13	    s.done(s.dve, p.st, p.mv, p.rstd)
14	def power(lanes, c, p, send=None):
15	    with lanes.tc.issue_after(send.ins) if send is not None else nullcontext():
16	        lanes.nc.gpsimd.tensor_tensor(p.rstd[:], p.rstd[:], c.minus_half[:], Alu.pow)
17	def centre(s, out, x, p):
18	    return s.dve.mark(s.lanes.nc.vector.tensor_scalar(out, x, p.mv[:, 0:1], p.rstd[:, 0:1], Alu.subtract, Alu.mult))
19	def turn(s, c, bank, ps, tiles, ready):
20	    s.claim(s.pe, bank)
21	    s.pe.wait(s.dve, ready)
22	    for n, t in enumerate(tiles):
23	        last = s.lanes.nc.tensor.transpose(ps[:, n * P:(n + 1) * P], t, c.ident[:])
24	    return s.pe.mark(last)
25	def scale(s, lane, out, ps, gain, bias):
26	    nc = s.lanes.nc
27	    if lane is s.dve:
28	        return lane.mark(nc.vector.tensor_scalar(out, ps, gain, bias, Alu.mult, Alu.add))
29	    return lane.mark(nc.scalar.activation(out, ps, Act.Identity, bias=bias, scale=gain))
~~~

norm.py uses P in its turn alone, at line 23, so dropping the import is safe; the printed lines do not show every caller's tile shape, so equal widths are likely. Does the check on the changed kernel confirm that moving w_q, w_k and w_v into ffn1 stays ordered and free of overlap?

## Verdict

1. The change moves w_q, w_k, w_v from the duet pumps into ffn1's pump (9 to 12), shrinks the duet pumps to 2, and folds transposes and copies into moves.
2. Space: the weights take 16*256*2 = 8 KB at ring 0, 9 and 54 KB. h0 lies at 8 and 17 KB, c0 at 62 KB, so they abut without overlap.
3. Heaviest risk, overwriting a live slot: each layer takes 1+1+4+4 = 10 of 7 slots, so layer 1's ups (takes 12 to 15) hold slots 5, 6, 0, 1 and its downs 2 to 5. ffn.py 37 gives the ups before line 66 pumps. c0, h0a and h0b pop the credits for 6, 0, 1; each weight follows on the same s.sp, which has already waited. Before, the weights came in later Sections.
4. Queue: 2+7+1+8+12+1 = 31 loads precede; the last down load still leads. The eleventh load waits for its ring's first DMA (stream.py 36); attend1 already pumps 12.
5. Duet: pieces 1 to 3 still bring keys[5] to keys[7]. Of value 4, at raw 0, the first half moves from piece 7 to piece 8, where the second half already came; value 5, over w_q, moves to last_rows, Sections after qkv(0). Tile likely orders across Sections; lib was not read.
6. Helpers: by_step callers seen pass s.dve; ended is a dict, and count 0 waits for nothing; nc and P are not missed. Some tile shapes and heads.project stay unread, weighed as small.

Forecast: passes.

## The check

~~~text
tile_stack_tinystar_lstm_stablelm.py: 35 modules, 1526 lines
Relative error of output 0 in the simulator: 4.693e-03
Relative error of output 1 in the simulator: 4.977e-03
Relative error of output 2 in the simulator: 6.113e-03
1 passed
~~~

## What the pass rests on

The check printed 1 passed with the three errors, so the moved weights ran without a reported hazard; it does not show why. The claim of slots[1] by h0b, just before w_k, guards the last up block. This look asks where lib/concourse names the race detector's RaceCondition.

~~~text
$ grep -rnE 'RaceCondition|race_detect|potentially conflicting' lib/concourse
(library or docs, not printed)
~~~

Those lines locate RaceCondition in race_detector.pyi 41 and its use in bass_interp.py, but do not show how two accesses are judged unordered. The patch puts w_k before h0b and drops its claim, leaving h0b guarded. Does the check then find w_k's write unordered against the matmuls that read slots[1]?

The claim of slots[1], popped by h0b and inherited by w_k on the same s.sp, makes the DMA of w_k wait until the fourth up block of layer 1, take 15 in slots[1], has been read by the tensor engine. With w_k issued before h0b and without a claim, s.sp has waited for slots 5, 6 and 0 alone in ffn1, so nothing orders the write at ring 9 to 17 KB after the up matmuls on ts_w1. The kernel should fail with a data race.

~~~diff
--- a/src/schedule.py
+++ b/src/schedule.py
@@ -25,7 +25,7 @@
     for load in values[12:14]:
         load.over(sl.w[2])
     w_back, w_in, h0a, h0b, c0, *rest = lstm_load.loads(ins, c, ls)
-    start = [c0.over(slots[6]), *rest, w_v.over(slots[6]), h0a.over(slots[0]), w_q.over(slots[0]), h0b.over(slots[1]), w_k.over(slots[1])]
+    start = [c0.over(slots[6]), *rest, w_v.over(slots[6]), h0a.over(slots[0]), w_q.over(slots[0]), w_k, h0b.over(slots[1])]
     wkv, w_q1, w_o1 = second[:3]
     return [*first, wkv, *keys[0], w_q1, w_o1, *keys[1], *second[3:9], w_back, w_in, *keys[2], *keys[3], *second[9:], *keys[4], *start,
             *(half for pair in keys[5:] for half in pair), *values, w_o]
~~~

The check should fail with a data race: the race detector likely raises RaceCondition between the DMA that writes sl_wk and the up matmuls of ffn1 that read ts_w1.

~~~text
tile_stack_tinystar_lstm_stablelm.py: 35 modules, 1526 lines
E   concourse.bass_interp.WorkerRaceCondition: Worker process crashed during simulation: 1 (exit code 1), 2 (exit code 1), 3 (exit code 1), 4 (exit code 1), 5 (exit code 1), 6 (exit code 1), 7 (exit code 1), 8 (exit code 1)
E   Worker 1 raised bass_rust.RaceCondition: Single-core race (core 0)
E   WRITE(timed_kernel/sl_wk_188) without proper synchronization with prior op READ(timed_kernel/ts_w1_132) which is PE instruction #931, but this WRITE is only synchronized with PE instructions through #930. The current op is SDMA packets on HWDGE queue of SP (qSPDynamicHW) engines 0,1,2,3,4,5,6,7,8,9,10,11,12,13,14,15 (#76 on engine 0).
E   Prior Instruction I-2021 :  PE Matmult wait:S[ring1]>=64 out=[dt.float32@banks45_set+256:[[1024, 128], [1, 128]]] in=[dt.bfloat16@timed_kernel/ts_ht_101_set:[[768, 128], [1, 128]], dt.bfloat16@timed_kernel/ts_w1_132_set:[[4608, 128], [6, 128]]] start_tensor_calc=True stop_tensor_calc=False tile_size=(128, 128) tile_position=(0, 0)  layer=timed_kernel
E   Current Instruction I-2085 :  SP DMACopy wait:S[ring1]>=80 out=[dt.bfloat16@timed_kernel/sl_wk_188_set:[[4096, 128], [256, 16], [1, 256]]] in=[dt.bfloat16@stablelm_w_k_set:[[1024, 32], [32768, 16], [1, 1024]]] queue=qSPDynamicHW mode=Copy oob_is_err=True cce_op=AluOpType.bypass single_packet=False dst_dge_shape=(262144, 4, 512, 16, 1048576, 32, 0, 1) ant_dge_precooked=False  update:S[ring1]+=16 layer=timed_kernel
E   Prior READ AP: PhysicalAccessPattern(ap=[[4608, 128], [6, 128]], offset=0, dtype=dt.bfloat16, dynamic_ap_info=None, memref='timed_kernel/ts_w1_132', memsetref='timed_kernel/ts_w1_132_set', shape_register=None, bass_ap=None)
E   Current WRITE AP: PhysicalAccessPattern(ap=[[16384, 32], [256, 16], [4096, 4], [1, 256]], offset=0, dtype=dt.bfloat16, dynamic_ap_info=None, memref='timed_kernel/sl_wk_188', memsetref='timed_kernel/sl_wk_188_set', shape_register=None, bass_ap=None)
E   Shadow view of prior READ:1034
E   Shadow view of current WRITE:1143
E   Prior Instruction Traceback:
E     File "test_sim_stack_tinystar_lstm_stablelm.py", line 1161, in test_tile_stack_tinystar_lstm_stablelm
E       _rtest()
E     File "test_sim_stack_tinystar_lstm_stablelm.py", line 867, in test_tile_stack_tinystar_lstm_stablelm
E       _ret = tile_stack_tinystar_lstm_stablelm_kernel(tc, ins, outs)
E     File "src/main.py:9, in tile_stack_tinystar_lstm_stablelm_kernel
E       schedule__run(tc, ins, outs)
E     File "src/schedule.py:50, in schedule__run
E       tinystar_layers__run(lanes, arena, c, ts, stream, exchange, ins, between, before_last, keys)
E     File "src/tinystar/layers.py:17, in tinystar_layers__run
E       tinystar_ffn__run(lanes, arena, c, p, l, keys, stream, ((1, 8), (1, 12))[l])
E     File "src/tinystar/ffn.py:63, in tinystar_ffn__run
E       groups = tinystar_ffn__up(s, arena, p, l, ups, tiles)
E     File "src/tinystar/ffn.py:33, in tinystar_ffn__up
E       last = nc.tensor.matmul(arena.bank(bank)[:, i * common_types__P:(i + 1) * common_types__P], lhsT=w[:, k, :], rhs=p.ht[:, k, :], start=k == 0, stop=k == tinystar_config__KT - 1)
E   Current Instruction Traceback:
E     File "test_sim_stack_tinystar_lstm_stablelm.py", line 1161, in test_tile_stack_tinystar_lstm_stablelm
E       _rtest()
E     File "test_sim_stack_tinystar_lstm_stablelm.py", line 867, in test_tile_stack_tinystar_lstm_stablelm
E       _ret = tile_stack_tinystar_lstm_stablelm_kernel(tc, ins, outs)
E     File "src/main.py:9, in tile_stack_tinystar_lstm_stablelm_kernel
E       schedule__run(tc, ins, outs)
E     File "src/schedule.py:50, in schedule__run
E       tinystar_layers__run(lanes, arena, c, ts, stream, exchange, ins, between, before_last, keys)
E     File "src/tinystar/layers.py:17, in tinystar_layers__run
E       tinystar_ffn__run(lanes, arena, c, p, l, keys, stream, ((1, 8), (1, 12))[l])
E     File "src/tinystar/ffn.py:66, in tinystar_ffn__run
E       stream.pump(s, loads[1])
E     File "src/common/stream.py:39, in pump
E       s.load(lane, out, in_, run=load.run)
E     File "src/common/order.py:56, in load
E       n = lane.mark((engine or self.lanes.nc.sync).dma_start(out=out, in_=in_, **cap), 16)
E   caused by RuntimeError: in instruction I-2085: OpDebugInfo(OpDebugInfoData { op_name: None, tensorizer_id: None, filename: Some("tile_stack_tinystar_lstm_stablelm.py"), lineno: Some(105), bass_funcname: Some("common_order__Section.load"), kernel_name: Some("test_tile_stack_tinystar_lstm_stablelm:timed_kernel"), 
E   (The other workers' errors are in this exception's `raised`, and on stderr.)
1 failed
~~~

## Why

In ffn1, src/tinystar/ffn.py line 37 gives each up slot's credit before the pump at line 66. In the changed kernel, which passed, h0b claims slots[1] on s.sp ahead of w_k, so the DMA of w_k, at ring 9 to 17 KB, follows the up matmuls that read ts_w1. With w_k issued before h0b and without over(slots[1]), RaceCondition was raised: the WRITE to sl_wk was synchronized with PE instructions through #930 only, while the READ of ts_w1 was #931. That run changed order and claim together, so it does not separate them; it tests neither w_q, w_v nor the duet pumps. In these runs, loads issued in ffn1 over an up slot held where s.sp had claimed that slot before the DMA, and w_k raced where the claim came after it.

Read before the verdict: src/schedule.py:1-75, src/common/stream.py:1-70, src/common/order.py:1-80, src/tinystar/ffn.py:1-80, src/stablelm/plan.py:1-70, src/lstm/plan.py:1-60, src/duet.py:1-80, src/lstm/start.py:1-60, src/common/norm.py:1-60.
